# Will this change to a Trainium2 kernel pass its check?

The kernel runs 3 model parts in a row (tinyllama, hgrn, minicpm2) on the 8 cores of one Trainium2 chip. It is written with Tile and Bass and kept as a source tree under src/, which a build step joins into one file. The check builds it, runs it in the instruction-level simulator with the race detector on, and compares the outputs with a reference. The source before the change passes.

## The change

~~~diff
--- a/src/common/boxes.py
+++ b/src/common/boxes.py
@@ -1,17 +1,23 @@
 from src.common.arena import Buf
-from src.common.chunks import COUNT, WIDTH
+from src.common.chunks import COUNT, HALF, HALVES, WIDTH
 from src.common.types import BF16, CORES, F32, P
+HID_TILES = 8
 PLAN = [
     *[Buf(f"box{c}{i}", (P, CORES * 2 * WIDTH), BF16, "start", "end") for c in range(COUNT) for i in range(2)],
     *[Buf(f"row_box{c}{i}", (CORES, WIDTH), F32, "start", "end") for c in range(COUNT) for i in range(2)],
+    *[Buf(f"y_box{i}", (HALF, CORES, 2 * P), BF16, "start", "end") for i in range(HALVES)],
+    Buf("hid_box", (P, CORES * HID_TILES * WIDTH), BF16, "start", "end"),
 ]
 class Boxes:
     def __init__(self, arena):
         self.wide = [[arena.take(f"box{c}{i}") for i in range(2)] for c in range(COUNT)]
         self.rows = [[arena.take(f"row_box{c}{i}") for i in range(2)] for c in range(COUNT)]
+        self.y = [arena.take(f"y_box{i}") for i in range(HALVES)]
+        self.hid = arena.take("hid_box")
         self.turn, self.row_turn = [0] * COUNT, [0] * COUNT
     def all(self):
-        return [box[:] for kind in (self.wide, self.rows) for pair in kind for box in pair]
+        pairs = [box for kind in (self.wide, self.rows) for pair in kind for box in pair]
+        return [box[:] for box in (*pairs, *self.y, self.hid)]
     def next(self, c, width=WIDTH, parts=2):
         box = self.wide[c][self.turn[c] % 2]
         self.turn[c] += 1
@@ -20,4 +26,7 @@
         box = self.rows[c][self.row_turn[c] % 2]
         self.row_turn[c] += 1
         return box[:]
+    def hidden(self, first, tiles):
+        lo, n = first * CORES * WIDTH, tiles * CORES * WIDTH
+        return self.hid[:, lo : lo + n].rearrange("p (r i t) -> p r i t", r=CORES, i=tiles)
 
--- a/src/common/exchange.py
+++ b/src/common/exchange.py
@@ -1,8 +1,8 @@
+from src.common.stream import SYNC
 from src.common.types import CORES
 CHIP = [list(range(CORES))]
-MOVES = 32
+MOVES = 48
 SPREAD = "R p j t -> S p R j t"
-DEAL = "R p S j t -> S p R j t"
 ROWS = "R p t -> S (R p) t"
 class Line:
     def __init__(self, tc, boxes):
@@ -10,19 +10,10 @@
         with tc.collective(replica_groups=CHIP, shared_outs=boxes, sems=MOVES, stream="line") as self.cc:
             self.cc.wait_entry_barrier(synchronizes=boxes)
             self.free = list(self.cc.sems)
-    def gather(self, dst, src, pattern=SPREAD):
-        self._move(dst, src, repeat=pattern)
-    def scatter(self, dst, src, pattern=DEAL):
-        self._move(dst, src, rearrange=pattern)
-    def _move(self, dst, src, **form):
+    def gather(self, dst, src, pattern=SPREAD, after=None):
         sem = self.free.pop(0)
-        inc = self.cc.remote_dma_broadcast_einops(dst, src, remote_sem=sem, **form)
-        self.cc.wait_inc(sem, inc, acquire=[dst])
-class Side:
-    def __init__(self, tc):
-        self.tc = tc
-    def gather(self, dst, src, pattern):
-        with self.tc.collective(replica_groups=CHIP, shared_outs=[dst], sems=1, stream="side") as cc:
-            inc = cc.remote_dma_broadcast_einops(dst, src, remote_sem=cc.sems[0], repeat=pattern)
-            cc.wait_inc(cc.sems[0], inc, acquire=[dst])
+        inc = self.cc.remote_dma_broadcast_einops(dst, src, remote_sem=sem, repeat=pattern)
+        if after is not None:
+            self.tc.add_manual_dep(self.cc.last_trigger.ins, after.ins.name, SYNC, reason="the receivers' buffer is free by then")
+        self.last = self.cc.wait_inc(sem, inc, acquire=[dst])
 
--- a/src/common/glu.py
+++ b/src/common/glu.py
@@ -2,8 +2,9 @@
 from src.common.matmul import accumulate
 from src.common.types import ACT, P
 class GateUp:
-    def __init__(self, kit, feed, weights, tiles, factors, hid):
+    def __init__(self, kit, feed, weights, tiles, factors, hid, box):
         self.kit, self.feed, self.weights, self.tiles, self.factors, self.hid = kit, feed, weights, tiles, factors, hid
+        self.box, self.hold = box, None
     def steps(self):
         return [lambda i=i: self.tile(i) for i in range(len(self.tiles))]
     def wave_steps(self, parts):
@@ -39,18 +40,25 @@
         nc.vector.tensor_mul(both[0:m], ps[0:m], self.factors.out[0:m].unsqueeze(1).to_broadcast([m, 2, t]))
         nc.scalar.activation(act[0:m], both[0:m, 0, :], ACT.Silu)
         nc.vector.tensor_mul(self.hid[0:m, i, :], act[0:m], both[0:m, 1, :])
-def down_steps(kit, hid, w_down, tiles, part, receivers, evac):
-    return [lambda s=s: down_pair(kit, hid, w_down, tiles, part, s, evac) for s in range(receivers)]
-def down_pair(kit, hid, w_down, tiles, part, s, evac):
-    ps = kit.bank("acc", [P, 2, hid.shape[-1]])
-    for j in range(2):
-        col = (2 * s + j) * P
-        accumulate(kit.nc, ps[:, j, :], [(w_down.at(i, col, P, m), hid[0:m, i, :]) for i, (_, m) in enumerate(tiles)])
-    evac.copy(part[:, s], ps[:])
-def close(kit, got, x1, out):
-    nc = kit.nc
-    ps = kit.bank("acc", list(x1.shape))
-    flat = [got[:, r].rearrange("p j t -> p (j t)") for r in range(got.shape[1])]
-    accumulate(nc, ps[:].rearrange("p j t -> p (j t)"), [(kit.consts.ident[:], x) for x in flat])
-    nc.vector.tensor_add(out, ps[:], x1)
+        if i % 2:
+            self.kit.line.gather(self.box[:, :, i - 1 : i + 1, :], self.hid[:, i - 1 : i + 1, :], after=self.hold)
+class Down:
+    def __init__(self, kit, box, w_down, tiles, x1, out):
+        self.kit, self.box, self.w, self.tiles, self.x1, self.out = kit, box, w_down, tiles, x1, out
+    def steps(self):
+        pairs = range(0, len(self.tiles), 2)
+        return [*[lambda i=i: self.pair(i) for i in pairs], self.leave]
+    def pair(self, first):
+        nc, t, last = self.kit.nc, self.out.shape[-1], len(self.tiles)
+        if first == 0:
+            self.ps = self.kit.bank("acc", [P, 2, t])
+        for r in range(self.box.shape[1]):
+            for i in range(first, min(first + 2, last)):
+                m = self.tiles[i][1]
+                for j in range(2):
+                    begin, end = first == r == i == j == 0, r == self.box.shape[1] - 1 and i == last - 1
+                    lhsT = self.w.at(r * last + i, j * P, P, m)
+                    nc.tensor.matmul(self.ps[:, j, :], lhsT, self.box[0:m, r, i, :], start=begin, stop=end, skip_group_check=True)
+    def leave(self):
+        self.kit.nc.vector.tensor_add(self.out, self.ps[:], self.x1)
 
--- a/src/common/kit.py
+++ b/src/common/kit.py
@@ -14,7 +14,6 @@
     stream: object
     boxes: object
     line: object
-    side: object
     consts: object = None
     vectors: object = None
     kept: dict = field(default_factory=dict)
--- a/src/common/outputs.py
+++ b/src/common/outputs.py
@@ -1,17 +1,16 @@
-from src.common.arena import Buf
 from src.common.chunks import HALF, HALVES, WIDTH
-from src.common.types import BF16, CORES, P
-PLAN = [Buf("y_all", (HALF, CORES, HALVES, 2 * P), BF16, "t_ffn1", "end")]
+from src.common.types import BF16, P
 def send(kit, c, y, tok, out):
-    nc, got = kit.nc, kit.arena.again("y_all")
+    nc = kit.nc
     ps = kit.bank("tr", [HALF, HALVES, 2, P], dtype=BF16)
     for i in range(HALVES):
         for j in range(2):
             nc.tensor.transpose(ps[:, i, j, :], y[:, j, i * HALF : (i + 1) * HALF], kit.consts.ident[:])
     nc.scalar.copy(tok[:], ps[:].rearrange("p i j f -> p i (j f)"))
-    kit.side.gather(got[:], tok[:], "R p i f -> S p R i f")
     owners = out.shape[-1] // (2 * P)
-    dst = out[c * WIDTH : (c + 1) * WIDTH, :].rearrange("(i p) (r f) -> p r i f", p=HALF, r=owners)
-    for i in range(HALVES):
-        nc.sync.dma_start(out=dst[:, :, i, :], in_=got[:, 0:owners, i, :])
+    for i, got in enumerate(kit.boxes.y):
+        kit.line.gather(got[:], tok[:, i, :], "R p f -> S p R f")
+        lo = c * WIDTH + i * HALF
+        store = nc.sync.dma_start(out=out[lo : lo + HALF, :].rearrange("p (r f) -> p r f", r=owners), in_=got[:, 0:owners, :])
+    return store
 
--- a/src/common/weights.py
+++ b/src/common/weights.py
@@ -8,9 +8,9 @@
 def bufs(name, k, n, parts, born, dies, p=P):
     return [Buf(f"{name}.{i}", (p, b - a, n), BF16, born, dies) for i, (a, b) in enumerate(part_sizes(k, parts))]
 class Weights:
-    def __init__(self, kit, name, k, parts):
+    def __init__(self, kit, name, k, parts, tiles=None):
         self.ranges = part_sizes(k, parts)
-        self.tiles = [kit.take(f"{name}.{i}") for i in range(parts)]
+        self.tiles = tiles or [kit.take(f"{name}.{i}") for i in range(parts)]
         self.place = {kk: (i, kk - a) for i, (a, b) in enumerate(self.ranges) for kk in range(a, b)}
     def at(self, k, lo, n, p=P):
         i, kk = self.place[k]
--- a/src/common/workspace.py
+++ b/src/common/workspace.py
@@ -1,7 +1,7 @@
 from src.common.arena import Buf
 from src.common.chunks import WIDTH
 from src.common.types import F32, P
-RING = 3
+RING = 2
 PLAN = [
     *[Buf(f"glu_both{i}", (P, 2, WIDTH), F32, "start", "end") for i in range(RING)],
     *[Buf(f"glu_act{i}", (P, WIDTH), F32, "start", "end") for i in range(RING)],
--- a/src/hgrn/close.py
+++ b/src/hgrn/close.py
@@ -1,8 +1,4 @@
-from src.common import glu, outputs
-def run(kit, c):
-    y = kit.take(f"h_y{c}")
-    glu.close(kit, kit.kept["h_got"][c], kit.kept["h_x1"][c][:], y[:])
-    kit.kept.setdefault("h_y", []).append(y)
+from src.common import outputs
 def store(kit, c):
-    outputs.send(kit, c, kit.kept["h_y"][c], kit.take(f"h_y_tok{c}"), kit.outs[1])
+    return outputs.send(kit, c, kit.kept["h_y"][c], kit.take(f"h_y_tok{c}"), kit.outs[1])
 
--- a/src/hgrn/config.py
+++ b/src/hgrn/config.py
@@ -16,6 +16,5 @@
     "hgrn_b_f": (ALL,),
     "hgrn_w_mgate": (None, ALL),
     "hgrn_w_mup": (None, ALL),
-    "hgrn_w_mdown": (ALL, None),
 }
 
--- a/src/hgrn/enter.py
+++ b/src/hgrn/enter.py
@@ -13,4 +13,5 @@
     kit.line.gather(ss_all, ss[:], ROWS)
     kit.line.gather(gy_all, gy[:])
     kit.kept.setdefault("h_in", []).append((gy_all, ss_all))
+    return kit.line.last
 
--- a/src/hgrn/ffn.py
+++ b/src/hgrn/ffn.py
@@ -1,27 +1,25 @@
 from src.common import glu, norms
-from src.common.evac import Evac
-from src.common.types import P
+from src.common.stream import Load
+from src.common.types import CORES, P
 from src.common.weights import Weights, rows, zipped
-from src.hgrn.config import D, HID_TILES, KT, OWNERS
+from src.hgrn.config import D, HID_TILES, KT, OWN, OWNERS
 def loads(kit):
     kit.kept["h_w_gu"] = pair = [Weights(kit, f"h_w_{name}", KT, 1) for name in ("gate", "up")]
     return zipped(*[w.loads((0, rows(kit.ins[f"hgrn_w_m{name}"]))) for w, name in zip(pair, ("gate", "up"))])
 def down_loads(kit):
-    kit.kept["h_w_down"] = w = Weights(kit, "h_w_down", len(HID_TILES), 1)
-    return w.loads((0, rows(kit.ins["hgrn_w_mdown"])))
+    tile = kit.take("h_w_down.0")
+    kit.kept["h_w_down"] = Weights(kit, "h_w_down", CORES * len(HID_TILES), 1, [tile])
+    return [Load(tile, ((tile[:], rows(kit.ins["hgrn_w_mdown"][:, kit.own_clipped(OWN, D)])),), own=True)]
 def gate_up(kit, c):
     gx_all, ss_all = kit.kept["h_feed"][c]
     rstd, hid = kit.take(f"h_rstd{c}"), kit.take(f"h_hid{c}")
     factors = norms.Factors(kit, ss_all[0:OWNERS, :], kit.take(f"h_rstd_col{c}"), rstd, D)
     feed = [(k, P, gx_all[:, k // 2, k % 2, :]) for k in range(KT)]
-    kit.kept.setdefault("h_hid", []).append(hid)
-    return glu.GateUp(kit, feed, kit.kept["h_w_gu"], HID_TILES, factors, hid).steps()
+    return glu.GateUp(kit, feed, kit.kept["h_w_gu"], HID_TILES, factors, hid, box(kit, c))
+def box(kit, c):
+    return kit.boxes.hidden(c * len(HID_TILES), len(HID_TILES))
 def down(kit, c):
-    part = kit.take(f"h_part{c}")
-    kit.nc.gpsimd.memset(part[:, OWNERS:], 0.0)
-    def send():
-        got = kit.boxes.next(c)
-        kit.line.scatter(got, part[:])
-        kit.kept.setdefault("h_got", []).append(got)
-    return glu.down_steps(kit, kit.kept["h_hid"][c], kit.kept["h_w_down"], HID_TILES, part, OWNERS, Evac(kit.nc)) + [send]
+    y = kit.take(f"h_y{c}")
+    kit.kept.setdefault("h_y", []).append(y)
+    return glu.Down(kit, box(kit, c), kit.kept["h_w_down"], HID_TILES, kit.kept["h_x1"][c][:], y[:]).steps()
 
--- a/src/hgrn/oproj.py
+++ b/src/hgrn/oproj.py
@@ -13,7 +13,7 @@
     got = kit.boxes.next(c)[0:CT]
     kit.line.gather(got, kit.kept["h_mixT"][c][:])
     kit.kept.setdefault("h_mix_all", []).append(got)
-def run(kit, c):
+def run(kit, c, after=None):
     nc = kit.nc
     w, mix, y = kit.kept["h_w_o"], kit.kept["h_mix_all"][c], kit.kept["t_y"][c]
     t = mix.shape[-1]
@@ -28,7 +28,7 @@
     norms.square_sums(kit, [sq[:, j, :] for j in range(2)], ss[:])
     gx_all, ss_all = kit.boxes.next(c), kit.boxes.next_row(c)
     kit.line.gather(ss_all, ss[:], ROWS)
-    kit.line.gather(gx_all, gx[:])
+    kit.line.gather(gx_all, gx[:], after=after)
     kit.kept.setdefault("h_x1", []).append(x1)
     kit.kept.setdefault("h_feed", []).append((gx_all, ss_all))
 
--- a/src/hgrn/plan.py
+++ b/src/hgrn/plan.py
@@ -3,19 +3,21 @@
 from src.common.chunks import HALF, HALVES, WIDTH
 from src.common.types import BF16, CORES, F32, P
 from src.hgrn.config import CH, CT, D, HID, HID_TILES, KT, OWN
+SCRATCH = ("pre", "side", "keep", "lose", "feed")
 PLAN = [
     *weights.bufs("h_w_yuf", KT, 3 * CH, 1, "t_attend", "h_mix"),
     Buf("h_w_o", (CT, 2 * CORES, OWN), BF16, "t_attend", "h_mix"),
     *weights.bufs("h_w_gate", KT, HID, 1, "t_attend", "h_ffn"),
     *weights.bufs("h_w_up", KT, HID, 1, "t_attend", "h_ffn"),
-    *weights.bufs("h_w_down", len(HID_TILES), D, 1, "t_mix", "h_ffn"),
+    *weights.bufs("h_w_down", CORES * len(HID_TILES), OWN, 1, "h_project", "h_ffn"),
     Buf("h_half_bias", (CT, 2), F32, "start", "h_mix"),
     *each("h_gy", (P, 2, WIDTH), BF16, "t_ffn1", "h_project"),
     *each("h_sq0", (P, 2, WIDTH), BF16, "t_ffn1", "h_project"),
     *each("h_ss0", (1, WIDTH), F32, "t_ffn1", "h_project"),
     *each("h_rstd0_col", (HALF, HALVES), F32, "h_project", "h_mix"),
     *each("h_rstd0", (P, WIDTH), F32, "h_project", "h_mix"),
-    *[b for m in range(2) for name in ("pre", "side", "keep", "lose", "feed", "trail") for b in each(f"h_{name}{m}_", (CT, 3 if name == "pre" else 1, WIDTH), F32, "h_project", "h_mix")],
+    *[Buf(f"h_{name}{m}", (CT, 3 if name == "pre" else 1, WIDTH), F32, "h_project", "h_mix") for m in range(2) for name in SCRATCH],
+    *[b for m in range(2) for b in each(f"h_trail{m}_", (CT, 1, WIDTH), F32, "h_project", "h_mix")],
     *each("h_mixT", (CT, 2, WIDTH), BF16, "h_project", "h_mix"),
     *each("h_x1", (P, 2, WIDTH), F32, "h_mix", "h_close"),
     *each("h_sq", (P, 2, WIDTH), BF16, "h_mix", "h_mix"),
@@ -24,7 +26,6 @@
     *each("h_rstd_col", (HALF, HALVES), F32, "h_ffn", "h_ffn"),
     *each("h_rstd", (P, WIDTH), F32, "h_ffn", "h_ffn"),
     *each("h_hid", (P, len(HID_TILES), WIDTH), BF16, "h_ffn", "h_ffn"),
-    *each("h_part", (P, CORES, 2, WIDTH), BF16, "h_ffn", "h_close"),
     *each("h_y", (P, 2, WIDTH), BF16, "h_close", "m_qkv"),
     *each("h_y_tok", (HALF, HALVES, OWN), BF16, "h_close", "m_qkv"),
 ]
--- a/src/hgrn/project.py
+++ b/src/hgrn/project.py
@@ -29,7 +29,8 @@
     scan(kit, c, m, ps, factors.out, mixT)
 def scan(kit, c, m, ps, rstd, mixT):
     nc = kit.nc
-    pre, side, keep, lose, feed, trail = (kit.take(f"h_{name}{m}_{c}") for name in ("pre", "side", "keep", "lose", "feed", "trail"))
+    pre, side, keep, lose, feed = (kit.arena.again(f"h_{name}{m}") for name in ("pre", "side", "keep", "lose", "feed"))
+    trail = kit.take(f"h_trail{m}_{c}")
     for i in range(3):
         nc.vector.tensor_mul(pre[:, i, :], ps[i][:], rstd[0:CT])
     nc.scalar.activation(side[:, 0], pre[:, 0, :], ACT.Silu)
--- a/src/minicpm2/oproj.py
+++ b/src/minicpm2/oproj.py
@@ -6,7 +6,7 @@
 def loads(kit):
     kit.kept["m_w_o"] = w = kit.take("m_w_o")
     return [whole(w, kit.ins["minicpm2_w_o"].rearrange("(g e) n -> e g n", e=E))]
-def run(kit):
+def run(kit, after=None):
     nc = kit.nc
     w, mix, part, got = kit.kept.pop("m_w_o"), kit.take("m_mix"), kit.take("m_part"), kit.boxes.next(COUNT - 1, B, KT)
     one = kit.bank("acc", [E, B * G])
@@ -16,7 +16,7 @@
     for m in range(KT):
         accumulate(nc, ps[:, m, :], [(w[:, g, m * P : (m + 1) * P], mix[:, :, g]) for g in range(G)])
     nc.scalar.copy(part[:], ps[:])
-    kit.line.gather(got, part[:])
+    kit.line.gather(got, part[:], after=after)
     kit.kept["m_x1"] = x1 = kit.take("m_x1")
     add_parts(kit, got, kit.kept["m_x"], x1[:])
 def add_parts(kit, got, x, out):
--- a/src/minicpm2/plan.py
+++ b/src/minicpm2/plan.py
@@ -5,10 +5,10 @@
 ROW = PAST + 1
 QKV = G * 2 * E + 2 * E + E
 PLAN = [
-    *weights.bufs("m_k_sb", B, POS_TILES * E, CACHE_PARTS, "h_project", "h_close"),
-    Buf("m_v_sb", (P, B, POS_TILES * E), BF16, "h_mix", "m_attend"),
+    *weights.bufs("m_k_sb", B, POS_TILES * E, CACHE_PARTS, "h_project", "h_ffn"),
+    Buf("m_v_sb", (P, B, POS_TILES * E), BF16, "h_ffn", "m_attend"),
     Buf("m_kT", (P, PAIRS, ROW), BF16, "h_ffn", "m_attend"),
-    Buf("m_w_once", (P, KT, (G + 2) * E), BF16, "h_mix", "h_close"),
+    Buf("m_w_once", (P, KT, (G + 2) * E), BF16, "h_mix", "h_ffn"),
     Buf("m_w_qkv", (P, KT, QKV), BF16, "h_ffn", "m_qkv"),
     Buf("m_w_o", (E, G, D), BF16, "h_ffn", "m_mix"),
     *weights.bufs("m_w_gate", KT, HID, 1, "h_close", "m_ffn"),
--- a/src/schedule.py
+++ b/src/schedule.py
@@ -1,9 +1,9 @@
-from src.common import boxes, consts, outputs, steps, workspace
+from src.common import boxes, consts, steps, workspace
 from src.common.arena import Arena
 from src.common.banks import Banks
 from src.common.chunks import COUNT
 from src.common.evac import Evac
-from src.common.exchange import Line, Side
+from src.common.exchange import Line
 from src.common.kit import Kit
 from src.common.stream import Stream
 from src.common.types import PE
@@ -31,11 +31,11 @@
 from src.tinyllama import qkv as t_qkv
 from src.tinyllama import vectors as t_vectors
 def run(tc, ins, outs):
-    plan = [*consts.PLAN, *workspace.PLAN, *boxes.PLAN, *outputs.PLAN, *t_plan.PLAN, *h_plan.PLAN, *m_plan.PLAN]
+    plan = [*consts.PLAN, *workspace.PLAN, *boxes.PLAN, *t_plan.PLAN, *h_plan.PLAN, *m_plan.PLAN]
     with tc.sbuf_pool(name="arena", bufs=1) as sbuf, tc.psum_pool(name="banks", bufs=1) as psum:
         arena = Arena(sbuf, plan)
         mail = boxes.Boxes(arena)
-        kit = Kit(tc, tc.nc, ins, outs, arena, Banks(psum), Stream(tc), mail, Line(tc, mail.all()), Side(tc))
+        kit = Kit(tc, tc.nc, ins, outs, arena, Banks(psum), Stream(tc), mail, Line(tc, mail.all()))
         with tc.manual_schedule(engines={PE}):
             first_loads(kit)
             first_layer(kit)
@@ -71,47 +71,46 @@
     for c in range(COUNT):
         mark = t_oproj.run(kit, c)
     push(late[6:] + t_ffn.down_loads(kit), after=mark)
-    wave = t_ffn.gate_up(kit, 0).wave_steps(4)
-    steps.run(wave)
-    tail = t_ffn.gate_up(kit, 1).steps()
-    steps.run(tail[:2])
+    steps.run(t_ffn.gate_up(kit, 0).wave_steps(4))
+    second = t_ffn.gate_up(kit, 1)
+    tail = second.steps()
+    steps.run(tail[:1])
     push(h_project.loads(kit) + h_oproj.loads(kit) + h_ffn.loads(kit))
     steps.run(t_ffn.down(kit, 0))
-    push(h_ffn.down_loads(kit))
-    steps.run(steps.weave(tail[2:], {2: [lambda: hand_over(kit, 0)]}))
+    second.hold = h_enter.run(kit, 0)
+    steps.run(tail[1:])
     push(m_cache.key_loads(kit))
     steps.run(t_ffn.down(kit, 1))
-def hand_over(kit, c):
-    t_close.run(kit, c)
-    h_enter.run(kit, c)
 def second_layer(kit):
+    push = kit.stream.push
+    push(h_ffn.down_loads(kit))
     steps.run(h_project.steps(kit, 0))
     h_oproj.send(kit, 0)
-    hand_over(kit, 1)
-    t_close.store(kit, 0)
-    h_oproj.run(kit, 0)
+    h_enter.run(kit, 1)
+    stored = t_close.store(kit, 0)
+    h_oproj.run(kit, 0, after=stored)
     steps.run(h_project.steps(kit, 1))
     h_oproj.send(kit, 1)
-    t_close.store(kit, 1)
-    kit.stream.push(m_qkv.loads(kit) + m_cache.value_loads(kit))
-    steps.run(h_ffn.gate_up(kit, 0))
+    push(m_qkv.loads(kit) + m_cache.value_loads(kit))
+    steps.run(h_ffn.gate_up(kit, 0).steps())
+    stored = t_close.store(kit, 1)
     h_oproj.run(kit, 1)
-    steps.run(h_ffn.down(kit, 0))
     m_cache.turn_keys(kit, Evac(kit.nc))
     m_setup.blanks(kit)
     m_qkv.double(kit)
-    steps.run(h_ffn.gate_up(kit, 1))
+    second = h_ffn.gate_up(kit, 1)
+    second.hold = stored
+    steps.run(second.steps())
+    steps.run(h_ffn.down(kit, 0))
     steps.run(h_ffn.down(kit, 1))
-    kit.stream.push(m_oproj.loads(kit) + m_ffn.loads(kit))
-    h_close.run(kit, 0)
-    h_close.run(kit, 1)
+    push(m_oproj.loads(kit) + m_ffn.loads(kit))
 def third_layer(kit):
     m_qkv.enter(kit)
-    h_close.store(kit, 0)
-    h_close.store(kit, 1)
     m_qkv.run(kit)
     m_attention.run(kit)
-    m_oproj.run(kit)
+    stored = h_close.store(kit, 0)
+    m_oproj.run(kit, after=stored)
     m_ffn.run(kit)
+    h_close.store(kit, 1)
     m_close.run(kit)
 
--- a/src/tinyllama/close.py
+++ b/src/tinyllama/close.py
@@ -1,8 +1,4 @@
-from src.common import glu, outputs
-def run(kit, c):
-    y = kit.take(f"t_y{c}")
-    glu.close(kit, kit.kept["t_got"][c], kit.kept["t_x1"][c][:], y[:])
-    kit.kept.setdefault("t_y", []).append(y)
+from src.common import outputs
 def store(kit, c):
-    outputs.send(kit, c, kit.kept["t_y"][c], kit.take(f"t_y_tok{c}"), kit.outs[0])
+    return outputs.send(kit, c, kit.kept["t_y"][c], kit.take(f"t_y_tok{c}"), kit.outs[0])
 
--- a/src/tinyllama/config.py
+++ b/src/tinyllama/config.py
@@ -17,6 +17,6 @@
     "tinyllama_g_m": (ALL,),
     "tinyllama_w_gate": (None, ALL),
     "tinyllama_w_up": (None, ALL),
-    "tinyllama_w_down": (ALL, None),
+    "tinyllama_w_down": (None, ALL),
 }
 
--- a/src/tinyllama/ffn.py
+++ b/src/tinyllama/ffn.py
@@ -1,5 +1,4 @@
 from src.common import glu, norms
-from src.common.evac import Evac
 from src.common.stream import Load
 from src.common.types import CORES, P
 from src.common.weights import Weights, rows, zipped
@@ -8,21 +7,26 @@
     kit.kept["t_w_gu"] = pair = [Weights(kit, f"t_w_{name}", KT, GU_PARTS) for name in ("gate", "up")]
     return zipped(*[w.loads((0, rows(kit.ins[f"tinyllama_w_{name}"]))) for w, name in zip(pair, ("gate", "up"))])
 def down_loads(kit):
-    kit.kept["t_w_down"] = w = Weights(kit, "t_w_down", len(HID_TILES), len(HID_TILES))
-    src = kit.ins["tinyllama_w_down"]
-    return [Load(tile, ((tile[0:m, 0, :], src[lo : lo + m, :]),)) for tile, (lo, m) in zip(w.tiles, HID_TILES)]
+    kit.kept["t_w_down"] = w = Weights(kit, "t_w_down", CORES * len(HID_TILES), 2)
+    src = kit.ins["tinyllama_w_down"].rearrange("(r n) f -> n r f", r=CORES)
+    out = []
+    for part, tile in enumerate(w.tiles):
+        by_core = tile[:].rearrange("p (r i) f -> p r i f", i=len(HID_TILES))
+        cores = slice(part * CORES // 2, (part + 1) * CORES // 2)
+        out.append(Load(tile, tuple((by_core[0:m, :, i, :], src[lo : lo + m, cores]) for i, (lo, m) in enumerate(HID_TILES))))
+    return out
 def gate_up(kit, c):
     gx_all, ss_all = kit.kept["t_feed"][c]
     rstd, hid = kit.take(f"t_rstd{c}"), kit.take(f"t_hid{c}")
+    last, m = len(HID_TILES) - 1, HID_TILES[-1][1]
+    kit.nc.gpsimd.memset(hid[m:P, last, :], 0.0)
     factors = norms.Factors(kit, ss_all, kit.take(f"t_rstd_col{c}"), rstd, D)
     feed = [(2 * r + j, P, gx_all[:, r, j, :]) for r in range(CORES) for j in range(2)]
-    kit.kept.setdefault("t_hid", []).append(hid)
-    return glu.GateUp(kit, feed, kit.kept["t_w_gu"], HID_TILES, factors, hid)
+    return glu.GateUp(kit, feed, kit.kept["t_w_gu"], HID_TILES, factors, hid, box(kit))
+def box(kit):
+    return kit.boxes.hidden(0, len(HID_TILES))
 def down(kit, c):
-    part = kit.take(f"t_part{c}")
-    def send():
-        got = kit.boxes.next(c)
-        kit.line.scatter(got, part[:])
-        kit.kept.setdefault("t_got", []).append(got)
-    return glu.down_steps(kit, kit.kept["t_hid"][c], kit.kept["t_w_down"], HID_TILES, part, CORES, Evac(kit.nc)) + [send]
+    y = kit.take(f"t_y{c}")
+    kit.kept.setdefault("t_y", []).append(y)
+    return glu.Down(kit, box(kit), kit.kept["t_w_down"], HID_TILES, kit.kept["t_x1"][c][:], y[:]).steps()
 
--- a/src/tinyllama/plan.py
+++ b/src/tinyllama/plan.py
@@ -35,9 +35,8 @@
     *each("t_rstd", (P, WIDTH), F32, "t_ffn", "t_ffn1"),
     *weights.bufs("t_w_gate", KT, HID, GU_PARTS, "start", "t_ffn1"),
     *weights.bufs("t_w_up", KT, HID, GU_PARTS, "start", "t_ffn1"),
-    *weights.bufs("t_w_down", len(HID_TILES), D, len(HID_TILES), "start", "t_ffn1"),
+    *weights.bufs("t_w_down", CORES * len(HID_TILES), OWN, 2, "start", "t_ffn1"),
     *each("t_hid", (P, len(HID_TILES), WIDTH), BF16, "t_ffn", "t_ffn1"),
-    *each("t_part", (P, CORES, 2, WIDTH), BF16, "t_ffn", "h_project"),
     *each("t_y", (P, 2, WIDTH), BF16, "t_ffn1", "h_mix"),
     *each("t_y_tok", (HALF, HALVES, OWN), BF16, "h_project", "h_mix"),
 ]
~~~

## Review

The diff moves tile lifetimes in the plan files of hgrn and minicpm2, reshapes t_w_down and removes t_part in that of tinyllama, and adds shared boxes taken from the arena in src/common/boxes.py. This look asks how src/common/arena.py, imported by that file, places tiles by birth and death, and what take and again return or release.

~~~text
$ cat -n src/common/arena.py | sed -n '1,80p'
1	from dataclasses import dataclass
2	from concourse import mybir
3	from src.common.chunks import COUNT
4	from src.common.epochs import INDEX
5	ALIGN = 64
6	LIMIT = 207 * 1024
7	@dataclass(frozen=True)
8	class Buf:
9	    name: str
10	    shape: tuple
11	    dtype: object
12	    born: str
13	    dies: str
14	    @property
15	    def bytes(self):
16	        n = mybir.dt.size(self.dtype)
17	        for extent in self.shape[1:]:
18	            n *= extent
19	        return -(-n // ALIGN) * ALIGN
20	    def meets(self, other):
21	        return INDEX[self.born] <= INDEX[other.dies] and INDEX[other.born] <= INDEX[self.dies]
22	def each(name, shape, dtype, born, dies):
23	    return [Buf(f"{name}{c}", shape, dtype, born, dies) for c in range(COUNT)]
24	def pack(bufs):
25	    at, placed = {}, []
26	    for b in sorted(bufs, key=lambda b: (INDEX[b.born] - INDEX[b.dies], -b.bytes)):
27	        taken = sorted((at[p.name], at[p.name] + p.bytes) for p in placed if p.meets(b))
28	        spot = 0
29	        for lo, hi in taken:
30	            if spot + b.bytes <= lo:
31	                break
32	            spot = max(spot, hi)
33	        at[b.name] = spot
34	        placed.append(b)
35	    top = max(at[b.name] + b.bytes for b in bufs)
36	    assert top <= LIMIT, f"the plan needs {top} bytes a partition"
37	    return at
38	class Arena:
39	    def __init__(self, pool, bufs):
40	        self.pool, self.bufs, self.at = pool, {b.name: b for b in bufs}, pack(bufs)
41	        assert len(self.bufs) == len(bufs), "two buffers of one name"
42	    def take(self, name):
43	        b = self.bufs.pop(name)
44	        return self.pool.tile(list(b.shape), b.dtype, name=name, offset=self.at[name])
45	    def again(self, name):
46	        b = self.bufs[name]
47	        return self.pool.tile(list(b.shape), b.dtype, name=name, offset=self.at[name])
48	    def take_chunks(self, name, count):
49	        return [self.take(f"{name}{i}") for i in range(count)]
~~~

src/common/arena.py showed that pack shares bytes between Bufs whose epoch ranges do not meet and asserts a top of at most 207*1024 bytes; take and again both call pool.tile at a fixed offset. This look asks how the epochs in src/common/epochs.py, imported there, order the births and deaths.

~~~text
$ cat -n src/common/epochs.py | sed -n '1,40p'
1	ORDER = (
2	    "start",
3	    "t_qkv",
4	    "t_attend",
5	    "t_mix",
6	    "t_ffn",
7	    "t_ffn1",
8	    "h_project",
9	    "h_mix",
10	    "h_ffn",
11	    "h_close",
12	    "m_qkv",
13	    "m_attend",
14	    "m_mix",
15	    "m_ffn",
16	    "m_close",
17	    "end",
18	)
19	INDEX = {name: i for i, name in enumerate(ORDER)}
~~~

Together with the epoch order, the shared bytes need the third layer's plan, where the diff shortens m_k_sb and m_w_once to h_ffn and moves m_v_sb. This look asks which other minicpm2 tiles are born at h_close and may take those bytes.

~~~text
$ cat -n src/minicpm2/plan.py | sed -n '1,60p'
1	from src.common import weights
2	from src.common.arena import Buf
3	from src.common.types import BF16, CORES, F32, P
4	from src.minicpm2.config import B, CACHE_PARTS, D, E, G, HEADS, HID, HID_TILES, KT, PAIRS, PAST, POS_TILES
5	ROW = PAST + 1
6	QKV = G * 2 * E + 2 * E + E
7	PLAN = [
8	    *weights.bufs("m_k_sb", B, POS_TILES * E, CACHE_PARTS, "h_project", "h_close"),
9	    Buf("m_v_sb", (P, B, POS_TILES * E), BF16, "h_mix", "m_attend"),
10	    Buf("m_kT", (P, PAIRS, ROW), BF16, "h_ffn", "m_attend"),
11	    Buf("m_w_once", (P, KT, (G + 2) * E), BF16, "h_mix", "h_close"),
12	    Buf("m_w_qkv", (P, KT, QKV), BF16, "h_ffn", "m_qkv"),
13	    Buf("m_w_o", (E, G, D), BF16, "h_ffn", "m_mix"),
14	    *weights.bufs("m_w_gate", KT, HID, 1, "h_close", "m_ffn"),
15	    *weights.bufs("m_w_up", KT, HID, 1, "h_close", "m_ffn"),
16	    Buf("m_w_down", (P, HID_TILES, D), BF16, "h_close", "m_ffn"),
17	    Buf("m_rot", (P, P), BF16, "start", "m_qkv"),
18	    Buf("m_pick", (P, E), BF16, "start", "m_mix"),
19	    Buf("m_spread", (B, HEADS), BF16, "start", "m_attend"),
20	    Buf("m_qb", (P, (PAIRS + 1) * HEADS), BF16, "h_close", "m_attend"),
21	    Buf("m_sq", (P, KT, B), BF16, "m_qkv", "m_ffn"),
22	    Buf("m_xg", (P, KT, B), F32, "m_qkv", "m_qkv"),
23	    Buf("m_h", (P, KT, B), BF16, "m_qkv", "m_qkv"),
24	    Buf("m_rstd_col", (B, 1), F32, "m_qkv", "m_qkv"),
25	    Buf("m_rstd", (P, B), F32, "m_qkv", "m_qkv"),
26	    Buf("m_raw", (P, G + 1, B), BF16, "m_qkv", "m_qkv"),
27	    Buf("m_v_new", (B, 2, E), BF16, "m_qkv", "m_attend"),
28	    Buf("m_v_rep", (HEADS, P), BF16, "m_qkv", "m_attend"),
29	    Buf("m_p", (HEADS, ROW), BF16, "m_attend", "m_attend"),
30	    Buf("m_top", (HEADS, 1), F32, "m_attend", "m_attend"),
31	    Buf("m_sum", (HEADS, 1), F32, "m_attend", "m_attend"),
32	    Buf("m_pT", (P, POS_TILES + 3, HEADS), BF16, "m_attend", "m_attend"),
33	    Buf("m_diag", (HEADS, 2, HEADS), BF16, "h_close", "m_attend"),
34	    Buf("m_halves", (P, HEADS), BF16, "m_attend", "m_mix"),
35	    Buf("m_mix", (E, B, G), BF16, "m_mix", "m_mix"),
36	    Buf("m_part", (P, KT, B), BF16, "m_mix", "m_ffn"),
37	    Buf("m_x1", (P, KT, B), F32, "m_mix", "m_close"),
38	    Buf("m_gx", (P, KT, B), BF16, "m_ffn", "m_ffn"),
39	    Buf("m_sq2", (P, KT, B), BF16, "m_ffn", "m_ffn"),
40	    Buf("m_rstd2", (B, 1), F32, "m_ffn", "m_ffn"),
41	    Buf("m_rstd_t", (P, B), F32, "m_ffn", "m_ffn"),
42	    Buf("m_both", (P, 2, HID_TILES, B), F32, "m_ffn", "m_ffn"),
43	    Buf("m_act", (P, HID_TILES, B), F32, "m_ffn", "m_ffn"),
44	    Buf("m_hid", (P, HID_TILES, B), BF16, "m_ffn", "m_ffn"),
45	    Buf("m_last", (P, KT, B), BF16, "m_ffn", "m_close"),
46	    Buf("m_y", (P, KT, B), BF16, "m_close", "end"),
47	    Buf("m_y_tok", (B, D), BF16, "m_close", "end"),
48	]
~~~

The epochs run h_ffn, h_close, m_qkv, m_attend, m_mix, m_ffn; m_p, m_pT, m_sum and m_halves are born at m_attend, while the diff leaves h_y and h_y_tok dying at m_qkv though the store now follows m_attention.run. So these tiles may share bytes. What are the sizes behind pack, from the constants named in the plans?

~~~text
$ grep -rnE '^(P|CORES|COUNT|WIDTH|HALF|HALVES|TOKENS|T|S|B|D|E|G|HEADS|HID|HID_TILES|KT|PAIRS|PAST|POS_TILES|CACHE_PARTS|CH|CT|OWN|OWNERS|GU_PARTS|QH|KV|H|DH|HD|N|PARTS|CACHE|POS|ROWS|GROUPS|[A-Z_]*PARTS|[A-Z]+_TILES)[ ,].*=' src
src/minicpm2/config.py:2:B = 24
src/minicpm2/config.py:3:PAIRS = 12
src/minicpm2/config.py:4:D = 1536
src/minicpm2/config.py:5:KT = 12
src/minicpm2/config.py:6:G = 3
src/minicpm2/config.py:7:E = 64
src/minicpm2/config.py:8:PAST = 640
src/minicpm2/config.py:9:POS_TILES = 5
src/minicpm2/config.py:10:CACHE_PARTS = 4
src/minicpm2/config.py:11:HEADS = B * G
src/minicpm2/config.py:12:HID = 480
src/minicpm2/config.py:13:HID_TILES = 4
src/minicpm2/config.py:16:OWNERS = 6
src/common/chunks.py:1:TOKENS = 384
src/common/chunks.py:2:COUNT = 2
src/common/chunks.py:3:WIDTH = TOKENS // COUNT
src/common/chunks.py:4:HALF = 96
src/common/chunks.py:5:HALVES = WIDTH // HALF
src/common/exchange.py:6:ROWS = "R p t -> S (R p) t"
src/common/types.py:5:P = 128
src/common/types.py:6:CORES = 8
src/common/types.py:8:PAIRS = ("core_a", "core_b")
src/tinyllama/config.py:2:D = 2048
src/tinyllama/config.py:3:KT = 16
src/tinyllama/config.py:4:HEADS = 4
src/tinyllama/config.py:5:E = 64
src/tinyllama/config.py:6:HID = 704
src/tinyllama/config.py:7:OWN = 256
src/tinyllama/config.py:8:HID_TILES = ((0, 128), (128, 128), (256, 128), (384, 128), (512, 128), (640, 64))
src/tinyllama/config.py:11:GU_PARTS = 4
src/hgrn/config.py:2:D = 1536
src/hgrn/config.py:3:KT = 12
src/hgrn/config.py:4:OWNERS = 6
src/hgrn/config.py:5:OWN = 256
src/hgrn/config.py:6:CH = 192
src/hgrn/config.py:7:CT = 96
src/hgrn/config.py:8:HID = 512
src/hgrn/config.py:9:HID_TILES = tuple((i * 128, 128) for i in range(4))
~~~

The offsets need every Buf that lies beneath or beside h_y, h_y_tok and the tiles of the third layer. This look asks which buffers the common modules declare, with shapes and epochs, before the change.

~~~text
$ grep -rnE 'Buf\(|each\(|bufs\(|def part_sizes|for i in range\(parts|base, |\* k // ' src/common
src/common/outputs.py:4:PLAN = [Buf("y_all", (HALF, CORES, HALVES, 2 * P), BF16, "t_ffn1", "end")]
src/common/arena.py:22:def each(name, shape, dtype, born, dies):
src/common/arena.py:23:    return [Buf(f"{name}{c}", shape, dtype, born, dies) for c in range(COUNT)]
src/common/consts.py:5:    Buf("ident", (P, P), BF16, "start", "end"),
src/common/consts.py:6:    Buf("ident_f32", (P, P), F32, "start", "end"),
src/common/consts.py:7:    Buf("mask", (P, P), BF16, "start", "t_attend"),
src/common/consts.py:8:    Buf("turn", (P, P), BF16, "start", "m_attend"),
src/common/consts.py:9:    Buf("ones_col", (P, 1), BF16, "start", "end"),
src/common/consts.py:10:    Buf("minus_half", (P, 1), F32, "start", "end"),
src/common/consts.py:11:    Buf("ones_rows", (8, P), F32, "start", "end"),
src/common/consts.py:12:    Buf("vec_rows", (P, P), BF16, "start", "t_qkv"),
src/common/consts.py:13:    Buf("vecs", (P, P), F32, "start", "end"),
src/common/weights.py:4:def part_sizes(n, parts):
src/common/weights.py:5:    return [(n * i // parts, n * (i + 1) // parts) for i in range(parts)]
src/common/weights.py:8:def bufs(name, k, n, parts, born, dies, p=P):
src/common/weights.py:9:    return [Buf(f"{name}.{i}", (p, b - a, n), BF16, born, dies) for i, (a, b) in enumerate(part_sizes(k, parts))]
src/common/weights.py:13:        self.tiles = [kit.take(f"{name}.{i}") for i in range(parts)]
src/common/boxes.py:5:    *[Buf(f"box{c}{i}", (P, CORES * 2 * WIDTH), BF16, "start", "end") for c in range(COUNT) for i in range(2)],
src/common/boxes.py:6:    *[Buf(f"row_box{c}{i}", (CORES, WIDTH), F32, "start", "end") for c in range(COUNT) for i in range(2)],
src/common/workspace.py:6:    *[Buf(f"glu_both{i}", (P, 2, WIDTH), F32, "start", "end") for i in range(RING)],
src/common/workspace.py:7:    *[Buf(f"glu_act{i}", (P, WIDTH), F32, "start", "end") for i in range(RING)],
src/common/norms.py:27:        for i in range(parts):
src/common/norms.py:37:    for i in range(parts):
~~~

The first layer's plan is named in the diff with t_w_down changed and t_part removed. This look asks which buffers of src/tinyllama/plan.py live into the h epochs and so meet hgrn tiles there.

~~~text
$ cat -n src/tinyllama/plan.py | sed -n '1,60p'
1	from src.common import weights
2	from src.common.arena import Buf, each
3	from src.common.chunks import HALF, HALVES, TOKENS, WIDTH
4	from src.common.types import BF16, CORES, F32, P
5	from src.tinyllama.config import D, E, GU_PARTS, HEADS, HID, HID_TILES, KT, OWN, TILES
6	QKV = HEADS * E + 3 * E
7	PLAN = [
8	    *[Buf(f"t_x{j}", (P, D), BF16, "start", "start") for j in range(TILES)],
9	    Buf("norm_junk0", (P, D), BF16, "start", "start"),
10	    Buf("norm_junk1", (P, D), BF16, "start", "start"),
11	    Buf("t_gain_raw", (P, KT), BF16, "start", "start"),
12	    Buf("t_gain", (P, KT), F32, "start", "start"),
13	    Buf("t_fac", (P, TILES), F32, "start", "t_qkv"),
14	    Buf("t_hT", (P, KT, TOKENS), BF16, "start", "t_qkv"),
15	    *weights.bufs("t_w_qkv", KT, QKV, 1, "start", "t_qkv"),
16	    Buf("t_cos_tok", (P, TILES, 4, 32), BF16, "start", "t_qkv"),
17	    Buf("t_sin_tok", (P, TILES, 4, 32), BF16, "start", "t_qkv"),
18	    *[Buf(f"t_{name}", (P, TOKENS), BF16, "start", "t_qkv") for name in ("cos", "sin")],
19	    *[Buf(f"t_rstd_{name}", (P, TOKENS), F32, "t_qkv", "t_qkv") for name in "kq"],
20	    *[Buf(f"t_raw{m}", (P, TOKENS), BF16, "t_qkv", "t_qkv") for m in range(3)],
21	    *[Buf(f"t_tmp{m}", (P, TOKENS), BF16, "t_qkv", "t_qkv") for m in range(3)],
22	    *[Buf(name, (P, TOKENS), BF16, "t_qkv", "t_attend") for name in ("t_q0", "t_q1", "t_k")],
23	    Buf("t_v", (P, TILES, E), BF16, "t_qkv", "t_attend"),
24	    *[Buf(f"t_p{j}", (P, HEADS, (j + 1) * P), BF16, "t_attend", "t_attend") for j in range(TILES)],
25	    *[Buf(f"t_pT{j}", (P, j + 1, HEADS, P), BF16, "t_attend", "t_attend") for j in range(TILES)],
26	    *[Buf(f"t_{name}{j}", (P, HEADS), F32, "t_attend", "t_attend") for j in range(TILES) for name in ("top", "sum")],
27	    *each("t_mixT", (P, 2, WIDTH), BF16, "t_attend", "t_mix"),
28	    *weights.bufs("t_w_o", KT, OWN, 1, "start", "t_mix"),
29	    Buf("t_x_own", (HALF, TOKENS // HALF, OWN), BF16, "start", "t_mix"),
30	    *each("t_x1", (P, 2, WIDTH), F32, "t_mix", "h_project"),
31	    *each("t_sq", (P, 2, WIDTH), BF16, "t_mix", "t_mix"),
32	    *each("t_gx", (P, 2, WIDTH), BF16, "t_mix", "t_ffn"),
33	    *each("t_ss", (1, WIDTH), F32, "t_mix", "t_ffn"),
34	    *each("t_rstd_col", (HALF, HALVES), F32, "t_ffn", "t_ffn1"),
35	    *each("t_rstd", (P, WIDTH), F32, "t_ffn", "t_ffn1"),
36	    *weights.bufs("t_w_gate", KT, HID, GU_PARTS, "start", "t_ffn1"),
37	    *weights.bufs("t_w_up", KT, HID, GU_PARTS, "start", "t_ffn1"),
38	    *weights.bufs("t_w_down", len(HID_TILES), D, len(HID_TILES), "start", "t_ffn1"),
39	    *each("t_hid", (P, len(HID_TILES), WIDTH), BF16, "t_ffn", "t_ffn1"),
40	    *each("t_part", (P, CORES, 2, WIDTH), BF16, "t_ffn", "h_project"),
41	    *each("t_y", (P, 2, WIDTH), BF16, "t_ffn1", "h_mix"),
42	    *each("t_y_tok", (HALF, HALVES, OWN), BF16, "h_project", "h_mix"),
43	]
~~~

With the printed sizes, pack in src/common/arena.py seems to set h_y0 and h_y1 of the h_close to m_qkv range inside h_w_down's bytes and m_pT on h_y0; the first layer's tiles stop at h_mix. What does a pool tile at a taken offset do in the library?

~~~text
$ grep -rnE 'offset.*(overlap|alias|tile)|overlap.*(tile|release|slot|offset)|release.*(tile|slot)|released|stale' docs
(library or docs, not printed)
~~~

The library's own source matters too, because h_y0 is taken in src/hgrn/ffn.py's down before the matmuls that read h_w_down. This look asks which library files decide the release of a tile that a later tile overlaps.

~~~text
$ grep -rnE 'def tile\(|overlap|released|release_|def release|deadlock|offset: int \| None' lib/concourse
(library or docs, not printed)
~~~

The docs grep pointed to docs/trainium-docs/programming-models/02-tile.md, lines 48 to 61, on hand-placed tiles; the library grep gave deadlock dumps in tile_scheduler.py. This look asks what a first write waits for.

~~~text
$ cat -n docs/trainium-docs/programming-models/02-tile.md | sed -n '44,72p'
(library or docs, not printed)
~~~

02-tile.md lines 48 to 66 showed that the first write of a tile placed with offset= waits for the last use of tiles written earlier on its bytes. Hazards: h_y0 under m_pT; h_y_tok0 under m_halves and m_p; h_y0 on h_w_down. Where are the attention tiles taken, and where is h_y read?

~~~text
$ grep -rnE '"m_(p|pT|top|sum|halves|diag)"|"h_y"|m_\{name|m_\{n\}|manual_schedule|"(acc|tr|pair|wide|gu)": ?[0-9]|bank\("tr"' src
src/minicpm2/setup.py:5:        kit.vectors.add(f"m_{name}", kit.ins[f"minicpm2_{name}"], KT)
src/minicpm2/setup.py:7:        kit.vectors.add_copies(f"m_{name}", kit.ins[f"minicpm2_{name}"], 4)
src/minicpm2/setup.py:17:    for name in ("m_qb", "m_diag"):
src/minicpm2/plan.py:29:    Buf("m_p", (HEADS, ROW), BF16, "m_attend", "m_attend"),
src/minicpm2/plan.py:30:    Buf("m_top", (HEADS, 1), F32, "m_attend", "m_attend"),
src/minicpm2/plan.py:31:    Buf("m_sum", (HEADS, 1), F32, "m_attend", "m_attend"),
src/minicpm2/plan.py:32:    Buf("m_pT", (P, POS_TILES + 3, HEADS), BF16, "m_attend", "m_attend"),
src/minicpm2/plan.py:33:    Buf("m_diag", (HEADS, 2, HEADS), BF16, "h_close", "m_attend"),
src/minicpm2/plan.py:34:    Buf("m_halves", (P, HEADS), BF16, "m_attend", "m_mix"),
src/minicpm2/attention.py:11:    p, pT, top, total = (kit.take(f"m_{name}") for name in ("p", "pT", "top", "sum"))
src/minicpm2/attention.py:12:    diag = kit.kept.pop("m_diag")
src/minicpm2/attention.py:14:    ps = kit.bank("tr", [P, POS_TILES + 1, HEADS], dtype=BF16)
src/minicpm2/attention.py:38:    halves = kit.kept["m_halves"] = kit.take("m_halves")
src/minicpm2/cache.py:20:        ps = kit.bank("tr", [P, POS_TILES, P], dtype=BF16)
src/minicpm2/qkv.py:24:    kit.line.gather(x, kit.kept["h_y"][COUNT - 1][:, :, WIDTH - B : WIDTH])
src/minicpm2/qkv.py:30:    sq, xg, h, rstd = (kit.take(f"m_{name}") for name in ("sq", "xg", "h", "rstd"))
src/minicpm2/oproj.py:13:    nc.tensor.matmul(one[:], kit.kept["m_mats"][1][:], kit.kept["m_halves"][:], start=True, stop=True)
src/schedule.py:39:        with tc.manual_schedule(engines={PE}):
src/common/outputs.py:7:    ps = kit.bank("tr", [HALF, HALVES, 2, P], dtype=BF16)
src/common/consts.py:49:        ps = self.kit.bank("tr", [P, P], dtype=BF16)
src/common/rope.py:11:    ps = kit.bank("tr", [P, tiles, P], dtype=BF16)
src/common/norms.py:17:    ps = kit.bank("tr", [1, row.shape[-1]])
src/common/norms.py:26:        ps = kit.bank("tr", [n, parts])
src/common/norms.py:36:    ps = kit.bank("tr", [P, parts * n])
src/tinyllama/attention.py:26:        ps = kit.bank("tr", [P, j + 1, P], dtype=BF16)
src/hgrn/close.py:5:    kit.kept.setdefault("h_y", []).append(y)
src/hgrn/close.py:7:    outputs.send(kit, c, kit.kept["h_y"][c], kit.take(f"h_y_tok{c}"), kit.outs[1])
src/hgrn/plan.py:28:    *each("h_y", (P, 2, WIDTH), BF16, "h_close", "m_qkv"),
~~~

The grep showed m_p, m_pT, m_top and m_sum taken at src/minicpm2/attention.py line 11, m_halves at line 38, and h_y read in close.py's send and in qkv.py line 24; PE is manual at schedule.py line 39. Do the attention's PE instructions need tiles that sit on h_y0?

~~~text
$ cat -n src/minicpm2/attention.py | sed -n '1,60p'
1	from src.common import softmax
2	from src.common.types import BF16, P
3	from src.minicpm2.config import E, G, HEADS, PAIRS, PAST, POS_TILES
4	def run(kit):
5	    nc = kit.nc
6	    qb, kT = kit.kept.pop("m_qb"), kit.kept.pop("m_kT")
7	    s = kit.bank("wide", [HEADS, 1024])
8	    for lo, hi in ((0, 512), (512, PAST + 1)):
9	        for i in range(PAIRS):
10	            nc.tensor.matmul(s[:, lo:hi], qb[:, i * HEADS : (i + 1) * HEADS], kT[:, i, lo:hi], start=i == 0, stop=i == PAIRS - 1)
11	    p, pT, top, total = (kit.take(f"m_{name}") for name in ("p", "pT", "top", "sum"))
12	    diag = kit.kept.pop("m_diag")
13	    softmax.rows(kit, s[:, 0 : PAST + 1], p[:], top[:], total[:], nc.vector)
14	    ps = kit.bank("tr", [P, POS_TILES + 1, HEADS], dtype=BF16)
15	    for slot in range(POS_TILES + 1):
16	        j = slot % POS_TILES
17	        nc.tensor.transpose(ps[:, slot, :], p[:, j * P : (j + 1) * P], kit.consts.ident[0:HEADS, 0:HEADS])
18	    nc.vector.tensor_copy(pT[:, 0 : POS_TILES + 1, :], ps[:])
19	    nc.vector.tensor_mul(diag[:, 0, :], kit.consts.ident[0:HEADS, 0:HEADS], p[:, PAST : PAST + 1].to_broadcast([HEADS, HEADS]))
20	    mix(kit, pT, diag)
21	def mix(kit, pT, diag):
22	    nc = kit.nc
23	    values = kit.kept["m_v_sb"][:].rearrange("p b n -> p (b n)")
24	    ps = kit.bank("acc", [P, 3, HEADS])
25	    nc.tensor.matmul(ps[:, 0:2, :], kit.kept["m_v_rep"][:], diag[:], start=True, stop=False)
26	    flat_p, flat_ps = pT[:].rearrange("p j c -> p (j c)"), ps[:].rearrange("p d c -> p (d c)")
27	    blocks = PAIRS * POS_TILES
28	    for block in range(blocks):
29	        (b0, j0), b1 = divmod(2 * block, POS_TILES), (2 * block + 1) // POS_TILES
30	        slot = j0 + 1
31	        nc.tensor.matmul(
32	            two(flat_ps, b0 * G, HEADS + b1 * G),
33	            values[:, block * P : (block + 1) * P],
34	            two(flat_p, j0 * HEADS + b0 * G, slot * HEADS + b1 * G),
35	            start=False,
36	            stop=block == blocks - 1,
37	        )
38	    halves = kit.kept["m_halves"] = kit.take("m_halves")
39	    for half in range(2):
40	        part = slice(E * half, E * half + E)
41	        nc.vector.tensor_copy(halves[part, :], ps[part, half, :])
42	def two(flat, a, b):
43	    return flat[:, a : a + 2 * (b - a)].rearrange("p (d s) -> p d s", d=2)[:, :, 0:G]
~~~

attention.py lines 17 to 18 and 31 to 34 write pT before PE matmuls read it, so PE does need a tile that may lie on h_y0, whose transposes outputs.py now issues afterwards. Do the hgrn Bufs outside the diff's hunks in src/hgrn/plan.py meet h_close to m_qkv?

~~~text
$ cat -n src/hgrn/plan.py | sed -n '1,34p'
1	from src.common import weights
2	from src.common.arena import Buf, each
3	from src.common.chunks import HALF, HALVES, WIDTH
4	from src.common.types import BF16, CORES, F32, P
5	from src.hgrn.config import CH, CT, D, HID, HID_TILES, KT, OWN
6	PLAN = [
7	    *weights.bufs("h_w_yuf", KT, 3 * CH, 1, "t_attend", "h_mix"),
8	    Buf("h_w_o", (CT, 2 * CORES, OWN), BF16, "t_attend", "h_mix"),
9	    *weights.bufs("h_w_gate", KT, HID, 1, "t_attend", "h_ffn"),
10	    *weights.bufs("h_w_up", KT, HID, 1, "t_attend", "h_ffn"),
11	    *weights.bufs("h_w_down", len(HID_TILES), D, 1, "t_mix", "h_ffn"),
12	    Buf("h_half_bias", (CT, 2), F32, "start", "h_mix"),
13	    *each("h_gy", (P, 2, WIDTH), BF16, "t_ffn1", "h_project"),
14	    *each("h_sq0", (P, 2, WIDTH), BF16, "t_ffn1", "h_project"),
15	    *each("h_ss0", (1, WIDTH), F32, "t_ffn1", "h_project"),
16	    *each("h_rstd0_col", (HALF, HALVES), F32, "h_project", "h_mix"),
17	    *each("h_rstd0", (P, WIDTH), F32, "h_project", "h_mix"),
18	    *[b for m in range(2) for name in ("pre", "side", "keep", "lose", "feed", "trail") for b in each(f"h_{name}{m}_", (CT, 3 if name == "pre" else 1, WIDTH), F32, "h_project", "h_mix")],
19	    *each("h_mixT", (CT, 2, WIDTH), BF16, "h_project", "h_mix"),
20	    *each("h_x1", (P, 2, WIDTH), F32, "h_mix", "h_close"),
21	    *each("h_sq", (P, 2, WIDTH), BF16, "h_mix", "h_mix"),
22	    *each("h_gx", (P, 2, WIDTH), BF16, "h_mix", "h_ffn"),
23	    *each("h_ss", (1, WIDTH), F32, "h_mix", "h_ffn"),
24	    *each("h_rstd_col", (HALF, HALVES), F32, "h_ffn", "h_ffn"),
25	    *each("h_rstd", (P, WIDTH), F32, "h_ffn", "h_ffn"),
26	    *each("h_hid", (P, len(HID_TILES), WIDTH), BF16, "h_ffn", "h_ffn"),
27	    *each("h_part", (P, CORES, 2, WIDTH), BF16, "h_ffn", "h_close"),
28	    *each("h_y", (P, 2, WIDTH), BF16, "h_close", "m_qkv"),
29	    *each("h_y_tok", (HALF, HALVES, OWN), BF16, "h_close", "m_qkv"),
30	]
~~~

src/hgrn/plan.py lines 22 and 23 showed that h_gx and h_ss end at h_ffn, so they do not move h_y. With h_y_tok at 145920, h_y0 is 147968 to 148736 and m_pT 147456 to 148608. Does the check stop at a circle of waits?

## Verdict

1. The change moves h_close.store(0) behind m_attention.run and store(1) behind m_ffn.run, but leaves h_y and h_y_tok in h_close to m_qkv (src/hgrn/plan.py:28-29). Before, both stores preceded m_qkv.run.
2. pack (arena.py:24-37) separates only meeting ranges. Worked from the printed sizes, m_diag ends at 145920. The two h_y_tok (1024 each) end at 147968, so h_y0 (768) is 147968-148736. For m_attend, m_halves is 145920-146112, m_p (1344) ends at 147456, and m_pT (1152) is 147456-148608. Thus m_pT lies on h_y0.
3. Tile makes a first write wait for the last use of tiles written earlier on those bytes (02-tile.md:48). h_y0's last use is the transposes in outputs.send, now behind attention.
4. attention.py:17 and 31-34 put PE instructions that need p and pT before those transposes. schedule.py:39 makes PE manual, likely in source order. The pT write waits for the transposes, which stand behind matmuls that need pT: a circle.
5. h_y0 and h_y1 also lie in h_w_down (143104-159488). Their first writes, in Down.leave, can wait for chunk 1's matmuls, likely a delay if two acc banks exist; the banks were not read.
6. m_halves on h_y_tok0, the box reuse and the collective's semaphores stay open but weigh less. The circle weighs most: the build likely reports a deadlock.

Forecast: deadlock.

## The check

~~~text
tile_stack_tinyllama_hgrn_minicpm2.py: 48 modules, 1400 lines
E   concourse.bass_interp.DeadlockException: Deadlock detected!
E   Tile m_pT_2645 (needed by I-2659, InstTensorCopy from src/minicpm2/attention.py:18) is waiting for a slot of tag 'offset=147456 bytes=1152 bufs=1 align_bytes=32' of pool 'arena' (bufs=1); live tiles on the bytes of that tag's free slots: h_y0_2358.
E   If tiles on the same bytes must be live at the same time, give one of them other bytes, for example with offset= or a larger ring window.
Core 0 deadlocked waiting for tile slot m_pT_2645 (space=SB, bytes=147456, tag=Some("offset=147456 bytes=1152 bufs=1 align_bytes=32_arena_95")) in I-2659
(cores stuck: [0]; every core's waits and its program are in check.log)
1 failed
~~~

## Finding the cause

The build stops with m_pT at 147456 waiting for h_y0, as the offsets gave. In that build m_pT of src/minicpm2/plan.py fell on bytes of h_y0 that the moved store had still to read. Does the check pass once the ranges of h_y and h_y_tok follow the new order of first write and last use?

The message names m_pT (offset 147456, 1152 bytes), needed by the copy at src/minicpm2/attention.py:18 and waiting for h_y0, still live on those bytes. The change moved h_close.store(0) behind m_attention.run and store(1) behind m_ffn.run in src/schedule.py, yet src/hgrn/plan.py still ends h_y at m_qkv, so pack in arena.py gave part of h_y0's bytes to m_pT. The copy waits for the transposes of h_y0 in outputs.send; PE, scheduled by hand, likely keeps those behind attention's matmuls, which read pT. That closes the circle. h_y is also taken in h_ffn's down, an epoch before its h_close birth, on h_w_down's bytes; h_y_tok is written only after attention.

~~~diff
--- a/src/hgrn/plan.py
+++ b/src/hgrn/plan.py
@@ -26,7 +26,7 @@
     *each("h_rstd_col", (HALF, HALVES), F32, "h_ffn", "h_ffn"),
     *each("h_rstd", (P, WIDTH), F32, "h_ffn", "h_ffn"),
     *each("h_hid", (P, len(HID_TILES), WIDTH), BF16, "h_ffn", "h_ffn"),
-    *each("h_y", (P, 2, WIDTH), BF16, "h_close", "m_qkv"),
-    *each("h_y_tok", (HALF, HALVES, OWN), BF16, "h_close", "m_qkv"),
+    *each("h_y", (P, 2, WIDTH), BF16, "h_ffn", "m_ffn"),
+    *each("h_y_tok", (HALF, HALVES, OWN), BF16, "m_mix", "m_ffn"),
 ]
 
~~~

The check likely passes: pack keeps h_y apart from the tiles of h_ffn to m_ffn and h_y_tok apart from those of m_mix and m_ffn, so attention no longer waits for the later transposes. The plan likely stays under 207*1024 bytes a partition.

~~~text
tile_stack_tinyllama_hgrn_minicpm2.py: 48 modules, 1400 lines
Relative error of output 0 in the simulator: 4.725e-03
Relative error of output 1 in the simulator: 6.317e-03
Relative error of output 2 in the simulator: 6.108e-03
1 passed
~~~

## Why

The change moves h_close.store(0) in src/schedule.py behind m_attention.run, while src/hgrn/plan.py still ends h_y at m_qkv, so pack in src/common/arena.py gave part of h_y0's bytes to m_pT, born at m_attend. The build stopped at the copy in src/minicpm2/attention.py:18: m_pT, at offset 147456, waited for h_y0, still live. That copy feeds the attention matmuls, which stand in the source before h_y0's transposes in outputs.send; src/schedule.py:39 schedules PE by hand. The passing patch changed both ends of h_y's and h_y_tok's ranges at once, so the runs do not isolate which edits were needed, nor PE's part. h_y's range ending at m_qkv held with both stores before m_qkv.run and failed with both after m_attention.run; ending at m_ffn, with the last store right after m_ffn.run, it held.

Read before the verdict: src/common/arena.py:1-80, src/common/epochs.py:1-40, src/minicpm2/plan.py:1-60, src/tinyllama/plan.py:1-60, docs/trainium-docs/programming-models/02-tile.md:44-72, src/minicpm2/attention.py:1-60, src/hgrn/plan.py:1-34.
